# Will this change to a Trainium2 kernel pass its check?

The kernel runs 3 model parts in a row (f5, fnetb, gmlpl) on the 8 cores of one Trainium2 chip. It is written with Tile and Bass and kept as a source tree under src/, which a build step joins into one file. The check builds it, runs it in the instruction-level simulator with the race detector on, and compares the outputs with a reference. The source before the change passes.

## The change

~~~diff
--- a/src/common/consts.py
+++ b/src/common/consts.py
@@ -18,7 +18,8 @@
 class Consts:
     def __init__(self, arena, region):
         at = region.take
-        self.raw = arena.place("tables32", at([128, WIDTH], F32), [128, WIDTH], F32)
+        self.raw = arena.place("eye32", at([128, 128], F32), [128, 128], F32)
+        self.raw_rest = arena.place("tables32", at([128, WIDTH - 128], F32), [128, WIDTH - 128], F32)
         self.all = arena.place("tables", at([128, WIDTH], BF16), [128, WIDTH], BF16)
         self.ones = arena.place("ones", at([128, 128], BF16), [128, 128], BF16)
         self.order = arena.place("order", at([128, 2], F32), [128, 2], F32)
@@ -28,16 +29,19 @@
         self.swap = self.all[:, 128:256]
         self.lower = self.all[:, 256:384]
         self.stack = self.all[:, 384:400]
-        self.eye32 = self.raw[:, 0:128]
+        self.eye32 = self.raw[:, :]
     def early(self, nc):
-        table = nc.inline_tensor(tables(), name="tables_f32")
-        return [(self.raw[:, :], table[:, :])]
+        eye, self.rest = nc.inline_tensor(tables()[:, :128].copy(), name="eye_f32"), nc.inline_tensor(tables()[:, 128:].copy(), name="tables_f32")
+        return [(self.raw[:, :], eye[:, :])]
     def late(self, nc):
         token, index = (nc.inline_tensor(x, name=n) for x, n in zip(order(), ("order_f32", "index_f32")))
-        return [(self.order[:, :], token[:, :]), (self.index[:, :], index[:].partition_broadcast(128))]
+        return [(self.raw_rest[:, :], self.rest[:, :]), (self.order[:, :], token[:, :]), (self.index[:, :], index[:].partition_broadcast(128))]
     def fill(self, nc, s):
-        self.ready = s.up("dve", nc.vector.tensor_copy(self.all[:, :], self.raw[:, :]))
+        self.ready = s.up("dve", nc.vector.tensor_copy(self.eye, self.raw[:, :]))
         self.filled = s.up("pool", nc.gpsimd.memset(self.minus_half[:, :], -0.5))
         s.up("pool", nc.gpsimd.memset(self.ones[:, :], 1.0))
-        s.keep(self.raw[:, :], self.all[:, :], self.ones[:, :], self.minus_half[:, :], by="pe dve pool")
+        s.keep(self.ones[:, :], self.minus_half[:, :], by="pe dve pool")
+    def fill_rest(self, nc, s):
+        s.up("dve", nc.vector.tensor_copy(self.all[:, 128:], self.raw_rest[:, :]))
+        s.keep(self.raw[:, :], self.raw_rest[:, :], self.all[:, :], by="pe dve")
 
--- a/src/common/stream.py
+++ b/src/common/stream.py
@@ -11,6 +11,13 @@
             with self.tc.tile_critical(name=f"load_{self.n}", done={(sem, 16): [dst.tensor.ap()]}):
                 queue.dma_start(out=dst, in_=src).then_inc(sem, 16)
             self.n += 1
+    def together(self, loads):
+        sem = self.ring[self.n % RING]
+        whole = {dst.tensor.name: dst.tensor.ap() for dst, _ in loads}
+        with self.tc.tile_critical(name=f"load_{self.n}", done={(sem, 16 * len(loads)): list(whole.values())}):
+            for dst, src in loads:
+                self.tc.nc.sync.dma_start(out=dst, in_=src).then_inc(sem, 16)
+        self.n += 1
     def step(self, engine):
         engine.nop().then_inc(self.pace, 1)
         self.steps += 1
--- /dev/null
+++ b/src/common/warm.py
@@ -0,0 +1,6 @@
+def warm(nc, arena, consts, bank, n, cols=400, at=0):
+    out = arena.bank(bank, cols, at=at)
+    for _ in range(n):
+        last = nc.tensor.matmul(out, consts.eye, consts.all[:, 0:cols], start=True, stop=True)
+    return last
+
--- a/src/f5/attention.py
+++ b/src/f5/attention.py
@@ -1,5 +1,6 @@
 from concourse import mybir
-from src.f5.config import E, KT, SCALE, T
+from src.common.warm import warm
+from src.f5.config import E, KT, SCALE, T, WARM_MIX
 ALU, ACTF, AX = mybir.AluOpType, mybir.ActivationFunctionType, mybir.AxisListType
 HALF = T // 2
 UNITS = 4
@@ -78,6 +79,8 @@
         at.mix(n)
         if n % 2:
             at.turn(n // 2)
+    s.wait(nc.tensor, at.spent[-1], at.top[-1])
+    s.up("pe", warm(nc, arena, consts, 4, WARM_MIX))
     s.keep(b.q0[:, :], b.q1[:, :], b.k0[:, :], b.k1[:, :], b.v[:, :, :, :], b.pT[:, :, :, :], b.mix[:, :, :], b.mixT[:, :], b.negmax16[:, :], b.rsum[:, :, :],
            consts.all[:, :], *arena.banks(*range(8)), by="pe act dve")
 
--- a/src/f5/config.py
+++ b/src/f5/config.py
@@ -5,4 +5,5 @@
 EPS = 1e-6
 SCALE = 0.125
 PER_CORE = D // CORES
+WARM_MOD, WARM_MIX, WARM_NORM = 40, 14, 16
 
--- a/src/f5/front.py
+++ b/src/f5/front.py
@@ -1,36 +1,41 @@
 from concourse import mybir
+from src.common.warm import warm
 from src.f5 import modulate, rope
-from src.f5.config import KT
+from src.f5.config import KT, WARM_MOD
 from src.f5.ln1 import FirstNorm
+from src.fnetb import tables
 ALU = mybir.AluOpType
-def run(nc, arena, s, b, consts, cols):
+def run(nc, arena, s, b, f, consts, early, cols):
     consts.fill(nc, s)
-    cols.turn(nc, s, arena.bank16(0, cols.n), consts)
-    silu = modulate.silu_cond(nc, s, b, cols)
+    early.turn(nc, s, arena.bank16(0, early.n), consts)
     first = FirstNorm(nc, arena, s, b, consts)
-    s.wait(nc.gpsimd, consts.filled)
+    norms = [first.tile(0)]
+    silu = modulate.silu_cond(nc, s, b, early)
+    norms.append(first.tile(1))
+    first.scale(0, norms[0])
     spread = rope.spread(nc, s, b)
+    first.scale(1, norms[1])
+    norms.append(first.tile(2))
+    first.scale(2, norms[2])
+    norms.append(first.tile(3))
+    first.scale(3, norms[3])
     free = rope.turn(nc, arena, s, b, consts, spread)
-    norms = [first.tile(0), first.tile(1)]
-    first.scale(0, norms[0])
-    norms.append(first.tile(2))
-    first.scale(1, norms[1])
-    first.turn(0, free)
-    norms.append(first.tile(3))
-    first.scale(2, norms[2])
+    ct = tables.turn(nc, arena, s, f, consts, 4)
+    cols.turn(nc, s, arena.bank16(2, cols.n), consts)
+    first.turn(0, {2: cols.ready, 4: ct[0], 5: ct[1], 6: free[0], 7: free[1]})
     first.turn(1)
-    first.scale(3, norms[3])
     first.turn(2)
     s.wait(nc.tensor, silu)
     out = arena.bank(7, 6, at=384)
     s.wait(nc.vector, modulate.product(nc, s, b, out))
-    own = s.up("dve", nc.vector.tensor_tensor(b.mod_own[:, :], out, cols.col("b_mod", 0, 6), ALU.add), b.mod_own[:, :])
-    s.wait(nc.tensor, own)
-    first.turn(3)
+    own = s.up("dve", nc.vector.tensor_tensor(b.mod_own[:, :], out, early.col("b_mod", 0, 6), ALU.add), b.mod_own[:, :])
+    first.turn(3, {7: own})
     for a in range(4, KT):
         norms.append(first.tile(a))
         first.scale(a, norms[a])
         first.turn(a)
+    consts.fill_rest(nc, s)
+    s.up("pe", warm(nc, arena, consts, 0, WARM_MOD, cols=128, at=384))
     s.keep(*b.w_mod.all(), b.silu[:, :], b.silu16[:, :], *b.x.all(), b.stats[:, :, :, :], b.mv[:, :, :], b.rstd[:, :, :], b.nbias[:, :, :],
            b.cs[:, :, :, :], b.cos2[:, :, :], b.sin2[:, :, :], by="pe act dve pool")
     s.keep(*arena.banks(*range(8)), by="pe act dve")
--- a/src/f5/ln1.py
+++ b/src/f5/ln1.py
@@ -19,12 +19,11 @@
         else:
             norm.bias(b.nbias[:, a, :])
             self.ready[a] = norm.by_act(b.x[a], b.x[a], b.nbias[:, a, :])
-    def turn(self, a, free=()):
+    def turn(self, a, free={}):
         nc, s, b = self.nc, self.s, self.b
         s.wait(nc.tensor, self.ready[a])
         for k in range(KD):
-            if k >= 6 and free:
-                s.wait(nc.tensor, free[k - 6])
+            s.wait(nc.tensor, free.get(k))
             out = self.arena.bank16(k, 128, at=a * 128)
             last = nc.tensor.transpose(out, b.x[a][:, k * 128 : (k + 1) * 128], self.consts.eye)
         return s.up("pe", last)
--- a/src/f5/oproj.py
+++ b/src/f5/oproj.py
@@ -1,5 +1,6 @@
 from concourse import mybir
-from src.f5.config import D, FF, KD, OWN
+from src.common.warm import warm
+from src.f5.config import D, FF, KD, OWN, WARM_NORM
 ALU = mybir.AluOpType
 def rows_times(nc, out, at, lhsT, rhs, n, bias, ones, wait=None):
     for k in range(n):
@@ -10,12 +11,15 @@
 def gated(nc, s, out, psum, gate, add):
     s.wait(nc.vector, s.up("dve", nc.vector.tensor_tensor(gate, psum, gate, ALU.mult)))
     return s.up("dve", nc.vector.tensor_tensor(out, gate, add, ALU.add))
-def project_out(nc, arena, s, b, consts, norm):
+def project_out(nc, arena, s, b, consts, norm, stream):
     halves = []
     for h in range(2):
         at = slice(h * 512, (h + 1) * 512)
         out = arena.bank(h, 512, rows=OWN)
         halves.append(s.up("pe", rows_times(nc, out, at, lambda k: b.mixR[:, k, :], lambda k: b.w_o[k], KD, b.rows[:, FF : FF + D], consts.ones)))
+        if h == 0:
+            stream.step(nc.tensor)
+    warm(nc, arena, consts, 4, WARM_NORM)
     marks = []
     for h in range(2):
         at = slice(h * 512, (h + 1) * 512)
--- a/src/f5/plan.py
+++ b/src/f5/plan.py
@@ -23,7 +23,7 @@
             mix=([128, KT, 128], BF16), mixT=([128, T], BF16), mixR=([128, KD, OWN], BF16))
         lay(rest(front), hidT=([128, KF, OWN], BF16), y=([OWN, D], BF16))
         lay(Region(*zones["front"]), rows=([1, FF + 2 * D], BF16), x1=([OWN, D], F32), xn1=([OWN, D], BF16), h2T=([128, KD, OWN], BF16))
-        lay(Region(*zones["fnet"]), cos2=([128, KT, 128], BF16), sin2=([128, KT, 128], BF16))
+        lay(Region(zones["fnet"][0] + 4096, 3072), cos2=([128, KT, 128], BF16), sin2=([128, KT, 128], BF16))
         lay(Region(*zones["f5"]), cs=([128, 2, KT, 32], BF16), cosT=([128, T], BF16), sinT=([128, T], BF16),
             x_own=([OWN, D], BF16), gates=([OWN, 2, D], F32), bv=([128, 128], BF16),
             nbias=([128, KT, 1], F32), mod_own=([128, 6], F32), mod=([128, 8, 6], F32), modT=([48, 128], F32),
--- a/src/f5/tail.py
+++ b/src/f5/tail.py
@@ -1,9 +1,9 @@
 from src.common.norm import Norm
 from src.f5 import ffn, norm2, oproj
 from src.f5.config import EPS, OWN
-def run(nc, arena, s, b, consts):
+def run(nc, arena, s, b, consts, stream):
     norm = Norm(nc, s, EPS, b.stats[0:OWN, 0, :, :], b.mv[0:OWN, 0, :], b.rstd[0:OWN, 0, :], consts.minus_half[0:OWN, :])
-    ready = oproj.project_out(nc, arena, s, b, consts, norm)
+    ready = oproj.project_out(nc, arena, s, b, consts, norm, stream)
     marks = norm2.second_norm(nc, arena, s, b, consts, norm, ready)
     hidden = ffn.up(nc, arena, s, b, consts, marks)
     ffn.down(nc, arena, s, b, consts, hidden, ready)
--- a/src/fnetb/layer.py
+++ b/src/fnetb/layer.py
@@ -13,17 +13,4 @@
            (f.bu0, f.bu1)[i][:, :], f.hT[:, :, :], cols.cols[:, :], consts.all[:, :], consts.ones[:, :], *arena.banks(*range(8)), by="pe act dve")
     s.keep(f.z[:, :], f.zn[:, :], f.res[:, :], f.stats[:, :, :], f.mv[:, :], f.rstd[:, :], f.nbias[:, :], (f.ga0, f.ga1)[i][:, :], (f.bab0, f.bab1)[i][:, :],
            consts.minus_half[:, :], by="act dve pool")
-def tables(nc, arena, s, f, consts, bank):
-    rows = f.ct_rows[:, :, :].rearrange("t w (a c u p) -> t w a u c p", a=2, c=8, u=2)
-    for j in range(4):
-        dst = f.ct_turn[:, :, j, :].rearrange("t w (c p) -> t w c p", c=8)
-        last = s.up("pool", nc.gpsimd.tensor_copy(dst, rows[:, :, 1 - j // 2, j % 2, :, :]))
-    s.wait(nc.tensor, last)
-    for part in range(2):
-        out = arena.bank16(bank + part, 512)
-        for j in range(4):
-            ins = nc.tensor.transpose(out[:, j * 128 : (j + 1) * 128], f.ct_turn[:, part, j, :], consts.eye)
-        s.wait(nc.scalar, s.up("pe", ins))
-        s.up("act", nc.scalar.mul(f.ct[:, :, part, :], out.rearrange("p (j t) -> p j t", j=4), (1.0, -1.0)[part]))
-    s.keep(f.ct_rows[:, :, :], f.ct_turn[:, :, :, :], f.ct[:, :, :, :], consts.all[:, :], *arena.banks(bank, bank + 1), by="pe act pool")
 
--- /dev/null
+++ b/src/fnetb/tables.py
@@ -0,0 +1,16 @@
+def turn(nc, arena, s, f, consts, bank):
+    rows = f.ct_rows[:, :, :].rearrange("t w (a c u p) -> t w a u c p", a=2, c=8, u=2)
+    for j in range(4):
+        dst = f.ct_turn[:, :, j, :].rearrange("t w (c p) -> t w c p", c=8)
+        last = s.up("pool", nc.gpsimd.tensor_copy(dst, rows[:, :, 1 - j // 2, j % 2, :, :]))
+    s.wait(nc.tensor, last)
+    free = []
+    for part in range(2):
+        out = arena.bank16(bank + part, 512)
+        for j in range(4):
+            ins = nc.tensor.transpose(out[:, j * 128 : (j + 1) * 128], f.ct_turn[:, part, j, :], consts.eye)
+        s.wait(nc.scalar, s.up("pe", ins))
+        free.append(s.up("act", nc.scalar.mul(f.ct[:, :, part, :], out.rearrange("p (j t) -> p j t", j=4), (1.0, -1.0)[part])))
+    s.keep(f.ct_rows[:, :, :], f.ct_turn[:, :, :, :], f.ct[:, :, :, :], by="pe act pool")
+    return free
+
--- a/src/schedule.py
+++ b/src/schedule.py
@@ -20,24 +20,20 @@
 ORDERED = (mybir.EngineType.PE, mybir.EngineType.Activation, mybir.EngineType.DVE, mybir.EngineType.Pool, mybir.EngineType.SP)
 K = 1024
 ZONES = dict(ffn=(0, 64 * K), fnet=(64 * K, 54 * K), proj=(118 * K, 16 * K), front=(134 * K, 49 * K), f5=(183 * K, 15 * K + 512), small=(198 * K + 512, 512), const=(199 * K, 5 * K), ct=(204 * K, 2 * K), act=(158 * K, 25 * K))
-def first_loads(nc, stream, b, cols, consts, ins):
-    vectors = [cols.load("cond", ins["f5_cond"][0, :])] + [cols.load(name, ins["f5_" + name]) for name in ("b_mod", "b_q", "b_k")]
-    vectors += [cols.load(f"{v}_a{i}", ins[f"fnetb_{v}_a{i}"]) for i in (0, 1) for v in "gb"]
-    vectors += [cols.load("g_g", ins["gmlpl_g_a0"]), cols.load("g_b", ins["gmlpl_b_a0"])]
+def first_loads(stream, b, f, early, cols, consts, ins, nc, me):
     x = [(dst, chunks(ins["f5_x"][256 * (2 - i) : 256 * (3 - i), :])) for i, dst in enumerate(b.x.all())]
     cs = [(b.cs[:, i, 2 * a : 2 * a + 2, :], chunks(ins["f5_" + n][256 * (2 - a) : 256 * (3 - a), :])) for i, n in enumerate(("cos", "sin")) for a in range(3)]
-    stream.load([*consts.early(nc), x[0], x[1], *b.w_mod.loads(ins["f5_w_mod"]), x[2]])
-    for dst, src in vectors + cs:
-        nc.scalar.dma_start(out=dst, in_=src)
-    nc.scalar.dma_start(out=b.bv[:, :], in_=ins["f5_b_v"].partition_broadcast(128))
+    names = [("b_q", "f5_b_q"), ("b_k", "f5_b_k")] + [(f"{v}_a{i}", f"fnetb_{v}_a{i}") for i in (0, 1) for v in "gb"] + [("g_g", "gmlpl_g_a0"), ("g_b", "gmlpl_b_a0")]
+    stream.load([*consts.early(nc), x[0]])
+    stream.together([early.load("cond", ins["f5_cond"][0, :]), early.load("b_mod", ins["f5_b_mod"])])
+    stream.load([x[1]])
+    stream.together(cs)
+    stream.load([*b.w_mod.loads(ins["f5_w_mod"]), x[2]])
+    stream.together([cols.load(name, ins[src]) for name, src in names] + [cols.load("b_u", ins["gmlpl_b_in0"][bass.ds(me * MINE, MINE)])])
+    stream.together(loads.token_tables(f, ins, me, 2 * (me // 2) + (me + 1) % 2))
     stream.load([(dst[:, :, :], chunks(ins["f5_w_" + n])) for n, dst in (("q", b.wq), ("k", b.wk), ("v", b.wv))])
-def own_rows(nc, b, cols, ins, pid):
-    dst, src = cols.load("b_u", ins["gmlpl_b_in0"][bass.ds(pid * MINE, MINE)])
-    nc.gpsimd.dma_start(out=dst, in_=src)
-    for i in range(3):
-        nc.gpsimd.dma_start(out=b.x_own[BLOCK * i : BLOCK * (i + 1), :], in_=ins["f5_x"][bass.ds(pid * BLOCK + 256 * (2 - i), BLOCK), :])
-def f5_weights(stream, b, ins):
-    stream.load(b.w_o.loads(ins["f5_w_o"]) + b.w_up.loads(ins["f5_w_up"]) + b.w_down.loads(ins["f5_w_down"]))
+    stream.load([(b.bv[:, :], ins["f5_b_v"].partition_broadcast(128)), *consts.late(nc)])
+    stream.together([(b.x_own[BLOCK * i : BLOCK * (i + 1), :], ins["f5_x"][bass.ds(me * BLOCK + 256 * (2 - i), BLOCK), :]) for i in range(3)])
 def f5_rows(stream, b, ins):
     at = 0
     for w, n in (("b_up", FF), ("b_o", D), ("b_down", D)):
@@ -64,7 +60,8 @@
     arena = Arena(nc, 206 * K)
     const = Region(*ZONES["const"])
     consts = Consts(arena, const)
-    parts = [("cond", 8), ("b_mod", 6), ("b_q", 1), ("b_k", 1)] + [(f"{v}_a{i}", 6) for i in (0, 1) for v in "gb"]
+    early = Columns(arena, const, "early", [("cond", 8), ("b_mod", 6)])
+    parts = [("b_q", 1), ("b_k", 1)] + [(f"{v}_a{i}", 6) for i in (0, 1) for v in "gb"]
     cols = Columns(arena, const, "vectors", parts + [("g_g", 8), ("g_b", 8), ("b_u", 3)])
     b = Buffers(arena, ZONES)
     f = FnetBuffers(arena, ZONES)
@@ -73,39 +70,37 @@
     scratch = nc.dram_tensor("gate_rows", [48, 128], F32)
     y0 = nc.dram_tensor("y0_rows", [CORES, OWN, D], BF16)
     y1 = nc.dram_tensor("y1_rows", [CORES, 64, 768], BF16)
-    pid = nc.partition_id()
-    me = nc.scalar.partition_id()
+    pid = nc.gpsimd.partition_id()
+    me = nc.sync.partition_id()
     with tc.manual_schedule(engines=set(ORDERED)):
-        first_loads(nc, stream, b, cols, consts, ins)
-        own_rows(nc, b, cols, ins, pid)
-        stream.load(consts.late(nc))
+        first_loads(stream, b, f, early, cols, consts, ins, nc, me)
         with open_to(tc, b.mod[:, :, :]) as cc:
             with sections.open("front", "pe act dve pool") as s:
-                front.run(nc, arena, s, b, consts, cols)
+                front.run(nc, arena, s, b, f, consts, early, cols)
             gather_columns(cc, b.mod, b.mod_own)
-        for dst, src in loads.token_tables(f, ins, me, 2 * (me // 2) + (me + 1) % 2):
-            nc.scalar.dma_start(out=dst, in_=src)
         with open_to(tc, b.mixR[:, :, :]) as cc:
             with sections.open("project", "pe act dve pool") as s:
                 project.run(nc, arena, s, b, cols, consts, stream)
             stream.hold()
-            f5_weights(stream, b, ins)
+            stream.load(b.w_o.loads(ins["f5_w_o"]))
             f5_rows(stream, b, ins)
             modulate.gates(nc, b, scratch)
+            stream.load(b.w_up.loads(ins["f5_w_up"]))
             with sections.open("attention", "pe act dve") as s:
                 attention.attend(nc, arena, b, consts, s)
-            with sections.open("tables", "pe act pool") as s:
-                fnet.tables(nc, arena, s, f, consts, 6)
             scatter_columns(cc, b.mixR, b.mixT)
-        stream.load(loads.weights(f, ins, 0))
         with open_to(tc, f.x0[:, :, :], f.xp[64:, :], y0[:, :, :], sems=3) as cc:
             with sections.open("tail", "pe act dve pool") as s:
-                tail.run(nc, arena, s, b, consts)
+                tail.run(nc, arena, s, b, consts, stream)
+            stream.hold()
+            stream.load(b.w_down.loads(ins["f5_w_down"]) + loads.weights(f, ins, 0)[0:1])
             to_sibling(tc, cc, [(f.xp[64:, :], b.y[0:64, 0:768])], 1)
             share_tokens(cc, f.x0, b.y[0:64, 0:768], block=True)
             to_first(tc, cc, lambda r: y0[r, :, :], b.y[:, :], 2)
         nc.gpsimd.tensor_copy(f.xp[0:64, :], b.y[0:64, 0:768])
+        stream.load(loads.weights(f, ins, 0)[1:4])
         stream.load(loads.vectors(f, ins, 0))
+        stream.load(loads.weights(f, ins, 0)[4:])
         nc.gpsimd.tensor_tensor(f.bab0[:, :], f.ba0[:, :], f.bd0[:, :], mybir.AluOpType.add)
         stream.load(loads.weights(f, ins, 1))
         stream.load(loads.vectors(f, ins, 1))
~~~

## Review

Nothing has been printed yet beyond the diff, which reorders loads, adds Columns "early", moves cos2 and sin2 within the fnet zone to 4096, and adds warm matmuls. This look at src/schedule.py asks how the sections, zones, stream and holds stand around the changed hunks.

~~~text
$ cat -n src/schedule.py | sed -n '40,119p'
40	    stream.load(b.w_o.loads(ins["f5_w_o"]) + b.w_up.loads(ins["f5_w_up"]) + b.w_down.loads(ins["f5_w_down"]))
41	def f5_rows(stream, b, ins):
42	    at = 0
43	    for w, n in (("b_up", FF), ("b_o", D), ("b_down", D)):
44	        stream.load([(b.rows[:, at : at + n], ins["f5_" + w].unsqueeze(0))])
45	        at += n
46	def blocks_of(out, rows, n):
47	    return [(out[256 * (n - 1 - k) : 256 * (n - k), :].rearrange("(c i) d -> c i d", i=BLOCK), rows[:, BLOCK * k : BLOCK * (k + 1), :]) for k in range(n)]
48	def gmlp_loads(nc, stream, g, ins, pid):
49	    w = ins["gmlpl_w_in0"]
50	    nc.gpsimd.dma_start(out=g.w_v[:, :, :], in_=chunks(w[:, bass.ds(pid * MINE + 3072, MINE)]))
51	    nc.gpsimd.dma_start(out=g.w_u[:, :, :], in_=chunks(w[:, bass.ds(pid * MINE, MINE)]))
52	    nc.gpsimd.dma_start(out=g.bv[:, :], in_=ins["gmlpl_b_in0"][bass.ds(pid * MINE + 3072, MINE)].unsqueeze(0))
53	    wp = ins["gmlpl_w_pos0"].rearrange("(c u q) t -> u c q t", c=8, u=2)
54	    bp = ins["gmlpl_b_pos0"].rearrange("(c u q) o -> o u c q", c=8, u=2)
55	    stream.load([(g.w_out[:, :, :], chunks(ins["gmlpl_w_out0"]))])
56	    stream.load([(g.wp_rows[:, u, :], wp[u]) for u in range(2)])
57	    stream.load([(g.bpos[:, u * 128 : (u + 1) * 128], bp[:, u]) for u in range(2)])
58	    stream.load([(dst[:, :], ins["gmlpl_" + n].partition_broadcast(128)) for n, dst in (("g_s0", g.gs), ("b_s0", g.bs))])
59	    stream.load([(g.bout[:, :], ins["gmlpl_b_out0"].unsqueeze(0))])
60	def run(tc, ins, outs):
61	    nc = tc.nc
62	    ins = {k: v[(slice(None),) * len(v.shape)] for k, v in ins.items()}
63	    outs = [v[:, :] for v in outs]
64	    arena = Arena(nc, 206 * K)
65	    const = Region(*ZONES["const"])
66	    consts = Consts(arena, const)
67	    parts = [("cond", 8), ("b_mod", 6), ("b_q", 1), ("b_k", 1)] + [(f"{v}_a{i}", 6) for i in (0, 1) for v in "gb"]
68	    cols = Columns(arena, const, "vectors", parts + [("g_g", 8), ("g_b", 8), ("b_u", 3)])
69	    b = Buffers(arena, ZONES)
70	    f = FnetBuffers(arena, ZONES)
71	    g = GmlpBuffers(arena, ZONES, 36 * K)
72	    sections, stream = Sections(tc), Stream(tc)
73	    scratch = nc.dram_tensor("gate_rows", [48, 128], F32)
74	    y0 = nc.dram_tensor("y0_rows", [CORES, OWN, D], BF16)
75	    y1 = nc.dram_tensor("y1_rows", [CORES, 64, 768], BF16)
76	    pid = nc.partition_id()
77	    me = nc.scalar.partition_id()
78	    with tc.manual_schedule(engines=set(ORDERED)):
79	        first_loads(nc, stream, b, cols, consts, ins)
80	        own_rows(nc, b, cols, ins, pid)
81	        stream.load(consts.late(nc))
82	        with open_to(tc, b.mod[:, :, :]) as cc:
83	            with sections.open("front", "pe act dve pool") as s:
84	                front.run(nc, arena, s, b, consts, cols)
85	            gather_columns(cc, b.mod, b.mod_own)
86	        for dst, src in loads.token_tables(f, ins, me, 2 * (me // 2) + (me + 1) % 2):
87	            nc.scalar.dma_start(out=dst, in_=src)
88	        with open_to(tc, b.mixR[:, :, :]) as cc:
89	            with sections.open("project", "pe act dve pool") as s:
90	                project.run(nc, arena, s, b, cols, consts, stream)
91	            stream.hold()
92	            f5_weights(stream, b, ins)
93	            f5_rows(stream, b, ins)
94	            modulate.gates(nc, b, scratch)
95	            with sections.open("attention", "pe act dve") as s:
96	                attention.attend(nc, arena, b, consts, s)
97	            with sections.open("tables", "pe act pool") as s:
98	                fnet.tables(nc, arena, s, f, consts, 6)
99	            scatter_columns(cc, b.mixR, b.mixT)
100	        stream.load(loads.weights(f, ins, 0))
101	        with open_to(tc, f.x0[:, :, :], f.xp[64:, :], y0[:, :, :], sems=3) as cc:
102	            with sections.open("tail", "pe act dve pool") as s:
103	                tail.run(nc, arena, s, b, consts)
104	            to_sibling(tc, cc, [(f.xp[64:, :], b.y[0:64, 0:768])], 1)
105	            share_tokens(cc, f.x0, b.y[0:64, 0:768], block=True)
106	            to_first(tc, cc, lambda r: y0[r, :, :], b.y[:, :], 2)
107	        nc.gpsimd.tensor_copy(f.xp[0:64, :], b.y[0:64, 0:768])
108	        stream.load(loads.vectors(f, ins, 0))
109	        nc.gpsimd.tensor_tensor(f.bab0[:, :], f.ba0[:, :], f.bd0[:, :], mybir.AluOpType.add)
110	        stream.load(loads.weights(f, ins, 1))
111	        stream.load(loads.vectors(f, ins, 1))
112	        for i in range(2):
113	            with open_to(tc, f.recv0[:, :], f.recv1[:, :], sems=2, tied=False) as cc:
114	                with sections.open(f"fnet{i}", "pe act dve pool") as s:
115	                    fnet.run(nc, arena, s, f, cols, consts, i)
116	                for h in range(2):
117	                    to_sibling(tc, cc, [(f.recv[h][0:64, :], f.part[h][64:, :]), (f.recv[h][64:, :], f.part[h][0:64, :])], h)
118	            if i == 0:
119	                with open_to(tc, f.x1[:, :, :]) as cc:
~~~

The lines show front, project, attention, tables and tail sections, with one hold after project at line 91. The change puts a second step in oproj and a second hold after tail. This look at src/common/stream.py asks how load picks its ring semaphore, and what hold and step count.

~~~text
$ cat -n src/common/stream.py | sed -n '1,40p'
1	RING = 8
2	class Stream:
3	    def __init__(self, tc):
4	        self.tc, self.n = tc, 0
5	        self.ring = [tc.alloc_semaphore(f"load_{i}") for i in range(RING)]
6	        self.pace, self.steps = tc.alloc_semaphore("pace"), 0
7	    def load(self, loads, queue=None):
8	        queue = queue or self.tc.nc.sync
9	        for dst, src in loads:
10	            sem = self.ring[self.n % RING]
11	            with self.tc.tile_critical(name=f"load_{self.n}", done={(sem, 16): [dst.tensor.ap()]}):
12	                queue.dma_start(out=dst, in_=src).then_inc(sem, 16)
13	            self.n += 1
14	    def step(self, engine):
15	        engine.nop().then_inc(self.pace, 1)
16	        self.steps += 1
17	    def hold(self):
18	        with self.tc.tile_critical(name=f"hold_{self.steps}", done={}):
19	            self.tc.nc.sync.wait_ge(self.pace, self.steps)
20	def chunks(w):
21	    return w.rearrange("(k p) n -> p k n", p=128)
~~~

The diff calls s.wait with free.get(k), which may be None, and drops the wait on consts.filled from front.py. This look over src asks where wait, keep and up are defined and where filled, ready, hold and step are used.

~~~text
$ grep -rnE 'def (wait|keep|up|take|place|open|bank|bank16|banks|turn|load|col)\(|consts\.(filled|ready|minus_half|index|order|swap|lower|stack|eye32|raw|ones)|stream\.(step|hold)' src
src/gmlpl/norm.py:6:    norm = Norm(nc, s, EPS, g.stats[0:ROWS, :, :], g.mv[0:ROWS, :], g.rstd[0:ROWS, :], consts.minus_half[0:ROWS, :])
src/gmlpl/norm.py:15:    s.keep(g.xcat[:, :], g.stats[:, :, :], g.mv[:, :], g.rstd[:, :], consts.minus_half[:, :], by="dve pool")
src/gmlpl/total.py:8:            nc.tensor.matmul(out, consts.ones[0:1, 0:16], g.bout[:, at], start=True, stop=False)
src/gmlpl/total.py:14:            mark = s.up("pe", nc.tensor.matmul(out, consts.stack, g.recv[u][:, at], start=False, stop=True))
src/gmlpl/total.py:19:    s.keep(g.bout[:, :], g.xcat[:, :], g.recv[0][:, :], g.recv[1][:, :], consts.all[:, :], consts.ones[:, :], *arena.banks(*range(4)), by="pe act dve")
src/gmlpl/tables.py:7:        masked = s.up("dve", nc.vector.scalar_tensor_tensor(rows, consts.index[:, :], consts.order[:, u : u + 1], rows, ALU.is_le, ALU.mult))
src/gmlpl/tables.py:21:    s.keep(g.wp_rows[:, :, :], g.wp_turn[:, :, :], g.wpT[:, :, :], consts.index[:, :], consts.order[:, :], consts.all[:, :], *arena.banks(bank), by="pe dve pool")
src/gmlpl/project.py:29:        s.wait(nc.scalar, s.up("pe", nc.tensor.matmul(out, consts.ones[0:1, :], g.bv[:, :], start=False, stop=True)))
src/gmlpl/project.py:49:           consts.ones[:, :], *arena.banks(*range(8)), by="pe act dve")
src/gmlpl/gate.py:7:        nc.tensor.matmul(out, consts.ones[0:1, :], g.bpos[:, :], start=True, stop=False)
src/gmlpl/gate.py:14:    power = s.up("pool", nc.gpsimd.tensor_tensor(g.vrstd[:, :, :], g.vmv[:, :, 1:2], consts.minus_half[:, :].unsqueeze(1).broadcast_to([128, KT, 1]), ALU.pow))
src/gmlpl/gate.py:48:           consts.ones[:, :], *arena.banks(*range(8)), by="pe act dve")
src/gmlpl/gate.py:49:    s.keep(g.vall[:, :, :], g.vmv[:, :, :], g.vrstd[:, :, :], consts.minus_half[:, :], by="dve pool")
src/schedule.py:91:            stream.hold()
src/common/section.py:6:    def up(self, line, ins, *final):
src/common/section.py:14:    def wait(self, engine, *marks):
src/common/section.py:18:    def keep(self, *tensors, by):
src/common/section.py:32:    def open(self, name, lines):
src/common/arena.py:12:    def take(self, shape, dtype):
src/common/arena.py:23:    def place(self, name, at, shape, dtype=BF16):
src/common/arena.py:26:    def bank(self, b, cols=BANK, rows=128, at=0):
src/common/arena.py:29:    def bank16(self, b, cols=2 * BANK, rows=128, at=0):
src/common/arena.py:32:    def banks(self, *numbers):
src/common/stream.py:7:    def load(self, loads, queue=None):
src/common/columns.py:10:    def load(self, name, vector):
src/common/columns.py:13:    def turn(self, nc, s, out, consts):
src/common/columns.py:14:        s.wait(nc.tensor, consts.ready)
src/common/columns.py:18:    def col(self, name, k=0, n=1):
src/fnetb/layer.py:6:    norm = Norm(nc, s, EPS, f.stats[:, :, :], f.mv[:, :], f.rstd[:, :], consts.minus_half[:, :])
src/fnetb/layer.py:13:           (f.bu0, f.bu1)[i][:, :], f.hT[:, :, :], cols.cols[:, :], consts.all[:, :], consts.ones[:, :], *arena.banks(*range(8)), by="pe act dve")
src/fnetb/layer.py:15:           consts.minus_half[:, :], by="act dve pool")
src/fnetb/norm2.py:6:    norm = Norm(nc, s, EPS, f.stats2[:, :, :], f.mv2[:, :], f.rstd2[:, :], consts.minus_half[:, :])
src/fnetb/norm2.py:18:    s.keep(f.recv[0][:, :], f.recv[1][:, :], f.stats2[:, :, :], f.mv2[:, :], f.rstd2[:, :], consts.minus_half[:, :], f.z[:, :], gb[:, :], bb[:, :], by="dve pool")
src/fnetb/ffn.py:4:def up(nc, arena, s, f, consts, i, marks):
src/fnetb/ffn.py:14:            last = nc.tensor.matmul(dst, bias[:, j * 128 : (j + 1) * 128], consts.ones[0:1, :], start=False, stop=True)
src/build.py:158:def load(name):
src/build.py:181:    def place(name):
src/f5/tail.py:5:    norm = Norm(nc, s, EPS, b.stats[0:OWN, 0, :, :], b.mv[0:OWN, 0, :], b.rstd[0:OWN, 0, :], consts.minus_half[0:OWN, :])
src/f5/tail.py:11:           b.x_own[:, :], b.y[:, :], b.gates[:, :, :], b.mod[:, :, :], consts.all[:, :], consts.ones[:, :], *arena.banks(*range(8)), by="pe act dve")
src/f5/tail.py:12:    s.keep(b.stats[:, :, :, :], b.mv[:, :, :], b.rstd[:, :, :], b.nbias[:, :, :], consts.minus_half[:, :], by="pe act dve pool")
(53 lines in all)
~~~

stream.py lines 1 to 19 show one ring semaphore per load, 16 per load, a ring of 8, and hold waiting on steps. The tail hunk imports Norm from src.common.norm, and the change drops front.py's gpsimd wait on consts.filled. This look asks which engine reads minus_half in Norm, and behind which wait.

~~~text
$ cat -n src/common/norm.py | sed -n '1,45p'
1	from concourse import mybir
2	ALU, ACTF = mybir.AluOpType, mybir.ActivationFunctionType
3	class Norm:
4	    def __init__(self, nc, s, eps, parts, mv, rstd, minus_half):
5	        self.nc, self.s, self.eps = nc, s, eps
6	        self.parts, self.mv, self.rstd, self.minus_half = parts, mv, rstd, minus_half
7	    def part(self, j, x):
8	        self.last = self.s.up("dve", self.nc.vector.bn_stats(out=self.parts[:, j, :], in_=x))
9	    def finish(self):
10	        nc, s, mv = self.nc, self.s, self.mv
11	        s.wait(nc.vector, self.last)
12	        s.wait(nc.vector, s.up("dve", nc.vector.bn_aggr(out=mv[:, 0:2], in_=self.parts)))
13	        s.wait(nc.gpsimd, s.up("dve", nc.vector.tensor_scalar_add(mv[:, 1:2], mv[:, 1:2], self.eps)))
14	        self.ready = s.up("pool", nc.gpsimd.tensor_tensor(self.rstd, mv[:, 1:2], self.minus_half, ALU.pow))
15	    def by_dve(self, out, x, mark=True):
16	        self.s.wait(self.nc.vector, self.ready)
17	        ins = self.nc.vector.tensor_scalar(out, x, self.mv[:, 0:1], self.rstd, ALU.subtract, ALU.mult)
18	        return self.s.up("dve", ins)
19	    def bias(self, out):
20	        self.s.wait(self.nc.vector, self.ready)
21	        self.biased = self.s.up("dve", self.nc.vector.tensor_scalar(out, self.mv[:, 0:1], -1.0, self.rstd, ALU.mult, ALU.mult))
22	    def by_act(self, out, x, bias):
23	        self.s.wait(self.nc.scalar, self.biased)
24	        return self.s.up("act", self.nc.scalar.activation(out, x, ACTF.Identity, bias=bias, scale=self.rstd))
~~~

norm.py line 14 shows the pow on gpsimd reading minus_half behind a dve mark alone (line 13), so hazard one is minus_half's memset against it. Others open: cos2/sin2 bytes in the fnet zone, banks 2, 4 to 7, ring counts, the pace. This look at src/common/section.py, found by the grep, asks how up, wait and keep work.

~~~text
$ cat -n src/common/section.py | sed -n '1,60p'
1	from contextlib import contextmanager
2	LINES = ("pe", "act", "dve", "pool", "dma")
3	class Section:
4	    def __init__(self, sems):
5	        self.sems, self.count, self.done, self.kept = sems, dict.fromkeys(sems, 0), {}, []
6	    def up(self, line, ins, *final):
7	        step = 16 if line == "dma" else 1
8	        self.count[line] += step
9	        ins.then_inc(self.sems[line], step)
10	        mark = (self.sems[line], self.count[line])
11	        if final:
12	            self.done.setdefault(mark, []).extend(final)
13	        return mark
14	    def wait(self, engine, *marks):
15	        for mark in marks:
16	            if mark is not None:
17	                engine.wait_ge(*mark)
18	    def keep(self, *tensors, by):
19	        self.kept.append((tensors, by))
20	    def close(self):
21	        for line, n in self.count.items():
22	            if n:
23	                self.done.setdefault((self.sems[line], n), [])
24	        for tensors, by in self.kept:
25	            for line in by.split():
26	                self.done[(self.sems[line], self.count[line])].extend(tensors)
27	class Sections:
28	    def __init__(self, tc):
29	        self.tc, self.turn = tc, dict.fromkeys(LINES, 0)
30	        self.sems = {line: [tc.alloc_semaphore(f"{line}_{i}") for i in range(2)] for line in LINES}
31	    @contextmanager
32	    def open(self, name, lines):
33	        sems = {}
34	        for line in lines.split():
35	            sems[line] = self.sems[line][self.turn[line] % 2]
36	            self.turn[line] += 1
37	        s = Section(sems)
38	        with self.tc.tile_critical(name=name, done=s.done):
39	            yield s
40	            s.close()
~~~

section.py lines 14 to 17 show wait as plain wait_ge on given marks, skipping None, so nothing on gpsimd replaces the dropped wait by itself. This look over docs asks what is said of order between two instructions on one engine and of the race detector.

~~~text
$ grep -rnE 'same engine|same-engine|own engine|program order|pipelin|race detect|drain|in.order|out of order' docs
(library or docs, not printed)
~~~

The grep leads to engines/04-gpsimd-engine.md, whose lines 133 to 145 speak of Pool instructions that follow each other. This look there asks which Pool pairs count as ordered and which are reported, for hazard one: memset of minus_half, then the pow.

~~~text
$ cat -n docs/trainium-docs/engines/04-gpsimd-engine.md | sed -n '108,152p'
(library or docs, not printed)
~~~

The page's lines 133 to 145 treat a Pool instruction that reads partitions which another Q7 core wrote in the instruction before it: without a wait the detector reports such a pair. The memset and the pow on minus_half do not cross cores. This look over lib asks whether the detector excuses pairs on one engine.

~~~text
$ grep -rnE '[Ss]ame.engine|race_detect|RaceDetect|unwaited|program order|in program|race detector' lib/concourse
(library or docs, not printed)
~~~

The grep lists many detector names; it pointed to race_detector.pyi from line 112. The gap between memset and pow must be known exactly. This look at src/f5/ln1.py asks what FirstNorm's tile issues and waits for before its pow, in the changed order.

~~~text
$ cat -n src/f5/ln1.py | sed -n '1,32p'
1	from src.common.norm import Norm
2	from src.f5.config import EPS, KD, KT
3	BY_DVE = (5,)
4	class FirstNorm:
5	    def __init__(self, nc, arena, s, b, consts):
6	        self.nc, self.arena, self.s, self.b, self.consts = nc, arena, s, b, consts
7	        self.ready = [None] * KT
8	    def tile(self, a):
9	        nc, s, b = self.nc, self.s, self.b
10	        norm = Norm(nc, s, EPS, b.stats[:, a, :, :], b.mv[:, a, :], b.rstd[:, a, :], self.consts.minus_half[:, :])
11	        for j in range(2):
12	            norm.part(j, b.x[a][:, j * 512 : (j + 1) * 512])
13	        norm.finish()
14	        return norm
15	    def scale(self, a, norm):
16	        b = self.b
17	        if a in BY_DVE:
18	            self.ready[a] = norm.by_dve(b.x[a], b.x[a])
19	        else:
20	            norm.bias(b.nbias[:, a, :])
21	            self.ready[a] = norm.by_act(b.x[a], b.x[a], b.nbias[:, a, :])
22	    def turn(self, a, free=()):
23	        nc, s, b = self.nc, self.s, self.b
24	        s.wait(nc.tensor, self.ready[a])
25	        for k in range(KD):
26	            if k >= 6 and free:
27	                s.wait(nc.tensor, free[k - 6])
28	            out = self.arena.bank16(k, 128, at=a * 128)
29	            last = nc.tensor.transpose(out, b.x[a][:, k * 128 : (k + 1) * 128], self.consts.eye)
30	        return s.up("pe", last)
~~~

ln1.py lines 8 to 14 and norm.py lines 11 to 14 show tile(0) putting only a dve-mark wait on gpsimd before the pow. Between memset and that tile, the new front.py places early.turn. This look at src/common/columns.py asks whether Columns.turn puts anything, above all a wait, on gpsimd.

~~~text
$ cat -n src/common/columns.py | sed -n '1,30p'
1	from src.common.arena import BF16, F32
2	class Columns:
3	    def __init__(self, arena, region, name, parts):
4	        self.first, n = {}, 0
5	        for part, rows in parts:
6	            self.first[part], n = n, n + rows
7	        self.n = n
8	        self.rows = arena.place(name + "_rows", region.take([128, 128], BF16), [n, 128], BF16)
9	        self.cols = arena.place(name + "_cols", region.take([128, n], F32), [128, n], F32)
10	    def load(self, name, vector):
11	        first, n = self.first[name], vector.shape[0] // 128
12	        return (self.rows[first : first + n, :], vector.rearrange("(k p) -> k p", p=128))
13	    def turn(self, nc, s, out, consts):
14	        s.wait(nc.tensor, consts.ready)
15	        s.wait(nc.vector, s.up("pe", nc.tensor.transpose(out, self.rows[:, :], consts.eye[0 : self.n, 0 : self.n])))
16	        self.ready = s.up("dve", nc.vector.tensor_copy(self.cols[:, :], out))
17	        s.keep(self.rows[:, :], self.cols[:, :], by="pe dve act")
18	    def col(self, name, k=0, n=1):
19	        at = self.first[name] + k
20	        return self.cols[:, at : at + n]
~~~

columns.py lines 13 to 17 put waits on tensor and vector alone, so none on gpsimd there; the memset and pow stay unwaited. What decides now is the detector's rule. This look over docs, beyond the gpsimd page, asks whether it counts an access pair on one engine without a wait as a race.

~~~text
$ grep -rnE 'race detector.*(engine|Pool|wait|order)|(engine|Pool|wait|order).*race detector|(same|one) engine.*(semaphore|wait)' docs
(library or docs, not printed)
~~~

04-gpsimd-engine.md lines 139 to 145, on raw Bass, give a report where a Pool instruction reads, without a wait, partitions that another Q7 core wrote in the Pool instruction just before it; this pair is not such a one, so hazard one stays open. Hazard two is cos2 and sin2 in the fnet zone at 4096, beside ct_turn. This look asks which placements share zones fnet or ct.

~~~text
$ grep -rnE 'zones\["(fnet|ct)"\]|ct_rows|ct_turn|gpsimd\.wait_ge|wait\(nc\.gpsimd|consts\.filled' src
src/gmlpl/tables.py:8:        s.wait(nc.gpsimd, masked)
src/gmlpl/gate.py:13:    s.wait(nc.gpsimd, s.up("dve", nc.vector.tensor_scalar_add(g.vmv[:, :, 1:2], g.vmv[:, :, 1:2], EPS)))
src/gmlpl/plan.py:13:        lay(Region(*zones["fnet"]), xcat=([128, D], BF16), xn=([ROWS, D], BF16), xall=([128, KT, D], BF16), recv0=([128, D], BF16), recv1=([128, D], BF16),
src/common/norm.py:13:        s.wait(nc.gpsimd, s.up("dve", nc.vector.tensor_scalar_add(mv[:, 1:2], mv[:, 1:2], self.eps)))
src/fnetb/norm1.py:27:    s.wait(nc.gpsimd, *scaled)
src/fnetb/norm1.py:28:    s.wait(nc.gpsimd, s.up("pool", nc.gpsimd.tensor_tensor(f.res[:, :], f.zn[:, :], ga[:, :], ALU.mult)))
src/fnetb/layer.py:17:    rows = f.ct_rows[:, :, :].rearrange("t w (a c u p) -> t w a u c p", a=2, c=8, u=2)
src/fnetb/layer.py:19:        dst = f.ct_turn[:, :, j, :].rearrange("t w (c p) -> t w c p", c=8)
src/fnetb/layer.py:25:            ins = nc.tensor.transpose(out[:, j * 128 : (j + 1) * 128], f.ct_turn[:, part, j, :], consts.eye)
src/fnetb/layer.py:28:    s.keep(f.ct_rows[:, :, :], f.ct_turn[:, :, :, :], f.ct[:, :, :, :], consts.all[:, :], *arena.banks(bank, bank + 1), by="pe act pool")
src/fnetb/norm2.py:20:        s.wait(nc.gpsimd, last)
src/fnetb/norm2.py:21:        s.wait(nc.gpsimd, s.up("pool", nc.gpsimd.tensor_scalar(f.x2[:, :], f.z[:, :], f.rstd2[:, :], None, ALU.mult)))
src/fnetb/plan.py:9:        first, second = Region(*zones["fnet"]), Region(*zones["ffn"])
src/fnetb/plan.py:13:        lay(Region(*zones["fnet"]), ct_rows=([128, 2, SLOTS * 128], BF16), ct_turn=([128, 2, SLOTS, 128], BF16))
src/fnetb/plan.py:23:        self.ct = arena.place("fn_ct", zones["ct"][0], [128, SLOTS, 2, MINE], BF16)
src/fnetb/loads.py:7:            out.append((f.ct_rows[32 * r : 32 * r + 32, part, :], ins["fnetb_" + name][bass.ds(core * 32 + 256 * block, 32), :]))
src/f5/project.py:78:        s.wait(nc.gpsimd, s.up("pool", nc.gpsimd.memset(dst, value)))
src/f5/front.py:11:    s.wait(nc.gpsimd, consts.filled)
src/f5/plan.py:26:        lay(Region(*zones["fnet"]), cos2=([128, KT, 128], BF16), sin2=([128, KT, 128], BF16))
~~~

The last grep shows fnetb/plan.py line 13 placing ct_rows and ct_turn at the fnet zone's start, and front.py line 11 as the only use of consts.filled through s.wait in src. What does the check report of the unwaited memset and pow on gpsimd?

## Verdict

1. The change splits the constant table, moves loads onto sync, reorders front.run, moves the ct turn into front and adds warm matmuls.
2. Before: consts.fill wrote minus_half by a gpsimd memset and marked it consts.filled. front.py line 11 made gpsimd wait for that mark before any norm.
3. Now: that wait is gone. FirstNorm.tile(0) follows fill and early.turn. columns.py lines 13 to 17 wait on tensor and vector only; ln1.py lines 8 to 14 add no gpsimd wait; norm.py line 13 makes gpsimd wait on a dve mark, and no line read makes that dve chain wait on the memset. norm.py line 14 then reads minus_half in the pow.
4. The gpsimd page, lines 133 to 145, says for raw Bass that the detector reports an unwaited pair in which a Pool instruction reads partitions that another Q7 core wrote in the Pool instruction just before it. This pair does not cross cores, so a report is likely, not proved. norm1.py line 28, norm2.py line 21 and f5/project.py line 78 wait on their own Pool writes.
5. Bank 0: first.turn(0) waits for the norm's act mark, which follows the early copy on dve. Banks 2 and 4 to 7 carry waits in the diff.
6. Open: wider fnet overlaps, the ring order and the second hold on sync, and bank 4 under the warm matmuls.
7. The weightiest risk is step 3: a data race on minus_half.

Forecast: data race.

## The check

~~~text
tile_stack_f5_fnetb_gmlpl.py: 39 modules, 1272 lines
E   concourse.bass_interp.WorkerRaceCondition: Worker process crashed during simulation: 1 (exit code 1), 2 (exit code 1), 3 (exit code 1), 4 (exit code 1), 5 (exit code 1), 6 (exit code 1), 7 (exit code 1), 8 (exit code 1)
E   Worker 1 raised bass_rust.RaceCondition: Single-core race (core 0)
E   READ(timed_kernel/minus_half_100) without proper synchronization with prior op WRITE(timed_kernel/minus_half_100) which is Pool instruction #5, but this READ is only synchronized with Pool instructions through #4.
E   Prior Instruction I-351 :  PL Memset out=[dt.float32@timed_kernel/minus_half_100_set:[[1, 128], [1, 1]]] mode=Const constant=3204448256  update:S[pool_0]++1 layer=timed_kernel
E   Current Instruction I-364 :  PL TensorTensor wait:S[dve_0]>=6 out=[dt.float32@timed_kernel/f5_rstd_159_set:[[6, 128], [1, 1]]] in=[dt.float32@timed_kernel/f5_mv_158_set+1:[[12, 128], [1, 1]], dt.float32@timed_kernel/minus_half_100_set:[[1, 128], [1, 1]]] op=AluOpType.pow  update:S[pool_0]++1 layer=timed_kernel
E   Prior WRITE AP: PhysicalAccessPattern(ap=[[1, 128], [1, 1]], offset=0, dtype=dt.float32, dynamic_ap_info=None, memref='timed_kernel/minus_half_100', memsetref='timed_kernel/minus_half_100_set', shape_register=None, bass_ap=None)
E   Current READ AP: PhysicalAccessPattern(ap=[[1, 128], [1, 1]], offset=0, dtype=dt.float32, dynamic_ap_info=None, memref='timed_kernel/minus_half_100', memsetref='timed_kernel/minus_half_100_set', shape_register=None, bass_ap=None)
E   Shadow view of prior WRITE:5
E   Shadow view of current READ:5
E   Prior Instruction Traceback:
E     File "test_sim_stack_f5_fnetb_gmlpl.py", line 1161, in test_tile_stack_f5_fnetb_gmlpl
E       _rtest()
E     File "test_sim_stack_f5_fnetb_gmlpl.py", line 867, in test_tile_stack_f5_fnetb_gmlpl
E       _ret = tile_stack_f5_fnetb_gmlpl_kernel(tc, ins, outs)
E     File "src/main.py:15, in tile_stack_f5_fnetb_gmlpl_kernel
E       schedule__run(tc, ins, outs)
E     File "src/schedule.py:79, in schedule__run
E       f5_front__run(nc, arena, s, b, f, consts, early, cols)
E     File "src/f5/front.py:9, in f5_front__run
E       consts.fill(nc, s)
E     File "src/common/consts.py:41, in fill
E       self.filled = s.up("pool", nc.gpsimd.memset(self.minus_half[:, :], -0.5))
E   Current Instruction Traceback:
E     File "test_sim_stack_f5_fnetb_gmlpl.py", line 1161, in test_tile_stack_f5_fnetb_gmlpl
E       _rtest()
E     File "test_sim_stack_f5_fnetb_gmlpl.py", line 867, in test_tile_stack_f5_fnetb_gmlpl
E       _ret = tile_stack_f5_fnetb_gmlpl_kernel(tc, ins, outs)
E     File "src/main.py:15, in tile_stack_f5_fnetb_gmlpl_kernel
E       schedule__run(tc, ins, outs)
E     File "src/schedule.py:79, in schedule__run
E       f5_front__run(nc, arena, s, b, f, consts, early, cols)
E     File "src/f5/front.py:12, in f5_front__run
E       norms = [first.tile(0)]
E     File "src/f5/ln1.py:13, in tile
E       norm.finish()
E     File "src/common/norm.py:14, in finish
E       self.ready = s.up("pool", nc.gpsimd.tensor_tensor(self.rstd, mv[:, 1:2], self.minus_half, common_norm__ALU.pow))
E   caused by RuntimeError: in instruction I-364: OpDebugInfo(OpDebugInfoData { op_name: None, tensorizer_id: None, filename: Some("tile_stack_f5_fnetb_gmlpl.py"), lineno: Some(447), bass_funcname: Some("common_norm__Norm.finish"), kernel_name: Some("test_tile_stack_f5_fnetb_gmlpl:timed_kernel"), 
E   (The other workers' errors are in this exception's `raised`, and on stderr.)
1 failed
~~~

## Finding the cause

The check reports a READ of minus_half by the pow, I-364, not ordered with its memset, I-351, both on Pool; the pow waits on dve_0 alone. The cause matches the dropped wait. Does restoring the wait on consts.filled ahead of first.tile(0) cure it, and does anything else show?

The message names the Memset I-351 on Pool, from consts.py line 41 in fill, and the pow TensorTensor I-364, from norm.py line 14, called by first.tile(0) at front.py line 12. The pow waits on dve_0 >= 6 alone, and the read is synchronized with Pool instructions through #4 while the write is #5. columns.py, ln1.py and norm.py, as printed, put no wait for the memset's mark on gpsimd. The hunk of src/f5/front.py that removed s.wait(nc.gpsimd, consts.filled) took away that wait; front.py line 11 of the source before the change had it, ahead of every norm of that section. Since fill still keeps the mark in consts.filled, the wait can stand again after FirstNorm is made.

~~~diff
--- a/src/f5/front.py
+++ b/src/f5/front.py
@@ -9,6 +9,7 @@
     consts.fill(nc, s)
     early.turn(nc, s, arena.bank16(0, early.n), consts)
     first = FirstNorm(nc, arena, s, b, consts)
+    s.wait(nc.gpsimd, consts.filled)
     norms = [first.tile(0)]
     silu = modulate.silu_cond(nc, s, b, early)
     norms.append(first.tile(1))
~~~

The race on minus_half should disappear, since gpsimd waits for its own memset before the first pow and so before the later ones. The kernel likely passes; the remaining risks are the loads' order on sync and the fnet bytes, which were not all read.

~~~text
tile_stack_f5_fnetb_gmlpl.py: 39 modules, 1273 lines
E   concourse.bass_interp.WorkerFailure: Worker process crashed during simulation: 1 (exit code 1), 2 (exit code 1), 3 (exit code 1), 4 (exit code 1), 5 (exit code 1), 6 (exit code 1), 7 (exit code 1), 8 (exit code 1)
E   Worker 1 raised RuntimeError: Attempt to read data for sbuf tensor timed_kernel/f5_w_down_0_109 (id: 22) accessed memory that's uninitialized [len(self.mem_ids) = 156]
E   caused by RuntimeError: in instruction I-1427: OpDebugInfo(OpDebugInfoData { op_name: None, tensorizer_id: None, filename: Some("tile_stack_f5_fnetb_gmlpl.py"), lineno: Some(706), bass_funcname: Some("f5_oproj__rows_times"), kernel_name: Some("test_tile_stack_f5_fnetb_gmlpl:timed_kernel"), 
E   (The other workers' errors are in this exception's `raised`, and on stderr.)
1 failed
~~~

The minus_half race is gone; now the w_down_0 tensor, which the trace places in rows_times of oproj, is read while unwritten. The change loads w_down after the tail section. This look at src/f5/plan.py asks where w_down lies and what shares those bytes.

~~~text
$ cat -n src/f5/plan.py | sed -n '1,45p'
1	from src.common.arena import BF16, F32, Region
2	from src.common.pieces import Cols, Rows
3	from src.f5.config import D, E, FF, KD, KF, KT, OWN, T
4	class Buffers:
5	    def __init__(self, arena, zones):
6	        def lay(region, **tensors):
7	            for name, (shape, dtype) in tensors.items():
8	                setattr(self, name, arena.place("f5_" + name, region.take(shape, dtype), shape, dtype))
9	        def rest(region):
10	            return Region(region.next, region.end - region.next)
11	        region = Region(*zones["ffn"])
12	        self.w_up = Cols(arena, region, "f5_w_up", [128, KD, FF], 4)
13	        self.w_down = Rows(arena, region, "f5_w_down", [128, KF, D], 4)
14	        self.w_o = Rows(arena, Region(*zones["proj"]), "f5_w_o", [128, KD, D], 2)
15	        front = Region(*zones["front"])
16	        lay(front, wq=([128, KD, 128], BF16), wk=([128, KD, 128], BF16), wv=([128, KD, 128], BF16), hT=([128, KD, T], BF16))
17	        region = rest(front)
18	        self.x = Rows(arena, region, "f5_x", [128, KT, D], 3)
19	        self.w_mod = Rows(arena, region, "f5_w_mod", [128, KD, 768], 2)
20	        lay(rest(front), qraw=([128, T], BF16), kraw=([128, T], BF16), rot=([128, T], BF16), rot2=([128, T], BF16),
21	            q0=([128, T], BF16), q1=([128, T], BF16), k0=([128, T], BF16), k1=([128, T], BF16),
22	            v=([128, KT, 2, E + 1], BF16), pT=([128, 2, KT, T // 2], BF16),
23	            mix=([128, KT, 128], BF16), mixT=([128, T], BF16), mixR=([128, KD, OWN], BF16))
24	        lay(rest(front), hidT=([128, KF, OWN], BF16), y=([OWN, D], BF16))
25	        lay(Region(*zones["front"]), rows=([1, FF + 2 * D], BF16), x1=([OWN, D], F32), xn1=([OWN, D], BF16), h2T=([128, KD, OWN], BF16))
26	        lay(Region(zones["fnet"][0] + 4096, 3072), cos2=([128, KT, 128], BF16), sin2=([128, KT, 128], BF16))
27	        lay(Region(*zones["f5"]), cs=([128, 2, KT, 32], BF16), cosT=([128, T], BF16), sinT=([128, T], BF16),
28	            x_own=([OWN, D], BF16), gates=([OWN, 2, D], F32), bv=([128, 128], BF16),
29	            nbias=([128, KT, 1], F32), mod_own=([128, 6], F32), mod=([128, 8, 6], F32), modT=([48, 128], F32),
30	            silu=([128, 8], F32), silu16=([128, 8], BF16), stats=([128, KT, 2, 6], F32), mv=([128, KT, 2], F32),
31	            rstd=([128, KT, 1], F32), negmax16=([128, 2 * KT], BF16), rsum=([128, 3, 1], F32))
~~~

plan.py lines 11 to 13 place w_up and w_down in the ffn zone, apart from the w_o and front tensors. The change also loads the first fnet weight with w_down. This look at src/fnetb/plan.py asks where the fnet weights lie.

~~~text
$ cat -n src/fnetb/plan.py | sed -n '1,40p'
1	from src.common.arena import BF16, F32, Region
2	from src.common.pieces import Cols, Rows
3	from src.fnetb.config import D, HALF_D, HALF_FF, KD, KF, MINE, SLOTS
4	class Buffers:
5	    def __init__(self, arena, zones):
6	        def lay(region, **tensors):
7	            for name, (shape, dtype) in tensors.items():
8	                setattr(self, name, arena.place("fn_" + name, region.take(shape, dtype), shape, dtype))
9	        first, second = Region(*zones["fnet"]), Region(*zones["ffn"])
10	        lay(first, cosd=([128, KD, D], BF16), sind=([128, KD, D], BF16))
11	        self.up = [Cols(arena, region, f"fn_up{i}", [128, KD, HALF_FF], 2) for i, region in enumerate((first, second))]
12	        self.down = [Rows(arena, region, f"fn_down{i}", [128, KF, D], 2) for i, region in enumerate((first, second))]
13	        lay(Region(*zones["fnet"]), ct_rows=([128, 2, SLOTS * 128], BF16), ct_turn=([128, 2, SLOTS, 128], BF16))
14	        rows = {f"{v}{i}": ([128, D], BF16) for i in (0, 1) for v in ("ga", "ba", "gb", "bb", "bd")}
15	        lay(Region(*zones["proj"]), **rows)
16	        lay(Region(*zones["act"]), x0=([128, SLOTS, D], BF16), uT=([128, KD, 2 * MINE], BF16), z=([128, D], F32), zn=([128, D], BF16),
17	            xT=([128, KD, MINE], BF16), hT=([128, KF, MINE], BF16), part0=([128, HALF_D], BF16), part1=([128, HALF_D], BF16),
18	            recv0=([128, HALF_D], BF16), recv1=([128, HALF_D], BF16), res=([128, D], F32))
19	        lay(Region(*zones["front"]), bu0=([1, HALF_FF], BF16), bu1=([1, HALF_FF], BF16), x2=([128, D], F32), bab0=([128, D], F32), bab1=([128, D], F32),
20	            nx16=([128, D], BF16), xp=([128, D], BF16), x1=([128, SLOTS, D], BF16))
21	        lay(Region(*zones["small"]), stats=([128, 2, 6], F32), mv=([128, 2], F32), rstd=([128, 1], F32), nbias=([128, 1], F32),
22	            stats2=([128, 2, 6], F32), mv2=([128, 2], F32), rstd2=([128, 1], F32))
23	        self.ct = arena.place("fn_ct", zones["ct"][0], [128, SLOTS, 2, MINE], BF16)
24	        self.x = (self.x0, self.x1)
25	        self.part, self.recv = (self.part0, self.part1), (self.recv0, self.recv1)
~~~

This look at src/fnetb/loads.py, seen in the earlier grep, asks which tensors weights(f, ins, 0) lists at its places 0 to 4, and in which order, since the change splits that list into three loads, all after the tail section.

~~~text
$ cat -n src/fnetb/loads.py | sed -n '1,30p'
1	from concourse import bass
2	from src.common.stream import chunks
3	def token_tables(f, ins, pid, sibling):
4	    out = []
5	    for part, name in enumerate(("cos_t", "sin_t")):
6	        for r, (core, block) in enumerate(((pid, 1), (pid, 0), (sibling, 1), (sibling, 0))):
7	            out.append((f.ct_rows[32 * r : 32 * r + 32, part, :], ins["fnetb_" + name][bass.ds(core * 32 + 256 * block, 32), :]))
8	    return out
9	def weights(f, ins, i):
10	    table = [(dst[:, :, :], chunks(ins["fnetb_" + n])) for n, dst in (("cos_d", f.cosd), ("sin_d", f.sind))] if i == 0 else []
11	    return table + f.up[i].loads(ins[f"fnetb_w_m{i}up"]) + f.down[i].loads(ins[f"fnetb_w_m{i}down"])
12	def vectors(f, ins, i):
13	    names = {"ga": "g_a", "ba": "b_a", "gb": "g_b", "bb": "b_b"}
14	    out = [(getattr(f, f"{v}{i}")[:, :], ins[f"fnetb_{n}{i}"].partition_broadcast(128)) for v, n in names.items()]
15	    out.append((getattr(f, f"bd{i}")[:, :], ins[f"fnetb_b_m{i}down"].partition_broadcast(128)))
16	    return out + [((f.bu0, f.bu1)[i][:, :], ins[f"fnetb_b_m{i}up"].unsqueeze(0))]
~~~

This look at src/f5/oproj.py, as the changed kernel now has it, asks where the second stream.step stands among the tensor instructions of the tail.

~~~text
$ cat -n src/f5/oproj.py | sed -n '1,45p'
1	from concourse import mybir
2	from src.common.warm import warm
3	from src.f5.config import D, FF, KD, OWN, WARM_NORM
4	ALU = mybir.AluOpType
5	def rows_times(nc, out, at, lhsT, rhs, n, bias, ones, wait=None):
6	    for k in range(n):
7	        if wait:
8	            wait(k)
9	        nc.tensor.matmul(out, lhsT(k), rhs(k)[:, at], start=k == 0, stop=False)
10	    return nc.tensor.matmul(out, ones[0:1, 0:OWN], bias[:, at], start=False, stop=True)
11	def gated(nc, s, out, psum, gate, add):
12	    s.wait(nc.vector, s.up("dve", nc.vector.tensor_tensor(gate, psum, gate, ALU.mult)))
13	    return s.up("dve", nc.vector.tensor_tensor(out, gate, add, ALU.add))
14	def project_out(nc, arena, s, b, consts, norm, stream):
15	    halves = []
16	    for h in range(2):
17	        at = slice(h * 512, (h + 1) * 512)
18	        out = arena.bank(h, 512, rows=OWN)
19	        halves.append(s.up("pe", rows_times(nc, out, at, lambda k: b.mixR[:, k, :], lambda k: b.w_o[k], KD, b.rows[:, FF : FF + D], consts.ones)))
20	        if h == 0:
21	            stream.step(nc.tensor)
22	    warm(nc, arena, consts, 4, WARM_NORM)
23	    marks = []
24	    for h in range(2):
25	        at = slice(h * 512, (h + 1) * 512)
26	        s.wait(nc.vector, halves[h])
27	        marks.append(gated(nc, s, b.x1[:, at], arena.bank(h, 512, rows=OWN), b.gates[:, 0, at], b.x_own[:, at]))
28	        s.wait(nc.vector, marks[h])
29	        norm.part(h, b.x1[:, at])
30	    return marks
~~~

oproj.py lines 20 and 21 put the second step inside the tail, fnetb/loads.py lines 9 to 11 start the weights list with cosd, and fnetb/plan.py line 10 puts cosd in the fnet zone, apart from w_down. Does loading w_down with w_up, ahead of the tail, cure the unwritten read?

The message names a read of f5_w_down_0 in I-1427, from rows_times, while its memory is uninitialized. The changed src/schedule.py loads w_up before attention, but loads w_down after the tail section, in stream.load(b.w_down.loads(...) + loads.weights(f, ins, 0)[0:1]), behind a second hold. The tail section, whose ffn.down call follows ffn.up in tail.py, precedes that load in the program, so no load of w_down stands ahead of the tail's reads, and they likely run on unwritten bytes. Before the change f5_weights loaded w_down ahead of attention. plan.py lines 11 to 13 place w_down in the ffn zone behind w_up, so it can be loaded with w_up, while the second hold still delays the cosd table.

~~~diff
--- a/src/schedule.py
+++ b/src/schedule.py
@@ -85,7 +85,7 @@
             stream.load(b.w_o.loads(ins["f5_w_o"]))
             f5_rows(stream, b, ins)
             modulate.gates(nc, b, scratch)
-            stream.load(b.w_up.loads(ins["f5_w_up"]))
+            stream.load(b.w_up.loads(ins["f5_w_up"]) + b.w_down.loads(ins["f5_w_down"]))
             with sections.open("attention", "pe act dve") as s:
                 attention.attend(nc, arena, b, consts, s)
             scatter_columns(cc, b.mixR, b.mixT)
@@ -93,7 +93,7 @@
             with sections.open("tail", "pe act dve pool") as s:
                 tail.run(nc, arena, s, b, consts, stream)
             stream.hold()
-            stream.load(b.w_down.loads(ins["f5_w_down"]) + loads.weights(f, ins, 0)[0:1])
+            stream.load(loads.weights(f, ins, 0)[0:1])
             to_sibling(tc, cc, [(f.xp[64:, :], b.y[0:64, 0:768])], 1)
             share_tokens(cc, f.x0, b.y[0:64, 0:768], block=True)
             to_first(tc, cc, lambda r: y0[r, :, :], b.y[:, :], 2)
~~~

The read of f5_w_down should find written bytes, because its load now stands before the tail in the program. The kernel likely passes; a further failure in the later fnet or gmlpl sections is possible, since no run of the changed kernel has reached them so far.

~~~text
tile_stack_f5_fnetb_gmlpl.py: 39 modules, 1273 lines
Relative error of output 0 in the simulator: 2.446e-03
Relative error of output 1 in the simulator: 4.562e-03
Relative error of output 2 in the simulator: 6.102e-03
1 passed
~~~

The fix was run again with one part left out at a time (lines of the changed kernel):
- src/f5/front.py:12: needed; without it: E   concourse.bass_interp.WorkerRaceCondition: Worker process crashed during simulation: 1 (exit code 1), 2 (exit code 1), 3 (exit code 1), 4 (exit code 1), 5 (exit code 1), 6 (exit code 1), 7 (exit c
- src/schedule.py:88: needed; without it: E   concourse.bass_interp.WorkerFailure: Worker process crashed during simulation: 1 (exit code 1), 2 (exit code 1), 3 (exit code 1), 4 (exit code 1), 5 (exit code 1), 6 (exit code 1), 7 (exit code 1)
- src/schedule.py:96: not needed, the check passes without it.

What is left of the fix, which passes:

~~~diff
--- a/src/f5/front.py
+++ b/src/f5/front.py
@@ -9,6 +9,7 @@
     consts.fill(nc, s)
     early.turn(nc, s, arena.bank16(0, early.n), consts)
     first = FirstNorm(nc, arena, s, b, consts)
+    s.wait(nc.gpsimd, consts.filled)
     norms = [first.tile(0)]
     silu = modulate.silu_cond(nc, s, b, early)
     norms.append(first.tile(1))
--- a/src/schedule.py
+++ b/src/schedule.py
@@ -85,7 +85,7 @@
             stream.load(b.w_o.loads(ins["f5_w_o"]))
             f5_rows(stream, b, ins)
             modulate.gates(nc, b, scratch)
-            stream.load(b.w_up.loads(ins["f5_w_up"]))
+            stream.load(b.w_up.loads(ins["f5_w_up"]) + b.w_down.loads(ins["f5_w_down"]))
             with sections.open("attention", "pe act dve") as s:
                 attention.attend(nc, arena, b, consts, s)
             scatter_columns(cc, b.mixR, b.mixT)
~~~

## Why

The change failed in two places. In src/f5/front.py it dropped the gpsimd wait on consts.filled, so the first pow (src/common/norm.py line 14) waited on dve_0 alone; the first run reported a RaceCondition between its read of minus_half and the Pool memset. In src/schedule.py it loaded w_down only after the tail section; with the wait restored, the next run stopped in rows_times on an uninitialized read of f5_w_down_0. With w_down also loaded before attention, the check passed; leaving out either part failed again.

The first try slipped by restoring the wait alone, while w_down's only load still stood after the tail.

Runs without the wait or the earlier load failed; the source before the change and the version that passed had the wait before front's first norm and a w_down load before the tail.

Read before the verdict: src/schedule.py:40-119, src/common/stream.py:1-40, src/common/norm.py:1-45, src/common/section.py:1-60, docs/trainium-docs/engines/04-gpsimd-engine.md:108-152, src/f5/ln1.py:1-32, src/common/columns.py:1-30.
